# Will this change to a Trainium2 kernel pass its check?

The kernel runs 3 model parts in a row (persimmon, moonl, qwen317) on the 8 cores of one Trainium2 chip. It is written with Tile and Bass and kept as a source tree under src/, which a build step joins into one file. The check builds it, runs it in the instruction-level simulator with the race detector on, and compares the outputs with a reference. The source before the change passes.

## The change

~~~diff
--- a/src/common/places.py
+++ b/src/common/places.py
@@ -9,7 +9,7 @@
     "source": _const(9248, 96), "vec_rows": _const(1632, 256), "vec_raw": _const(1888, 32), "vec_down": _const(1920, 64), "pick_i": _const(2848, 1152),
     "stats": (160 / 1024, *((2144 + 160 * i) / 1024 for i in range(4))),
     "rows": _const(4000, 4096),
-    "b_up_row": _const(4000, 2048), "gb": _const(6048, 1024), "products": (0.5, 7072 / 1024, 7584 / 1024), "products_next": _const(12192, 512), "mixed": (0.25, W + 126.5, W + 126.75), "inverse": (1 / 32, W + 127, W + 127 + 1 / 32), "kind": _const(1984, 128), "rank": _const(2112, 32),
+    "b_up_row": _const(4000, 2048), "gb": _const(6048, 1024), "products": (0.5, 7072 / 1024, 7584 / 1024), "products_next": _const(12192, 512), "b_v": (1, W + 127.125), "mixed": (0.25, W + 126.5, W + 126.75), "inverse": (1 / 32, W + 127, W + 127 + 1 / 32), "kind": _const(1984, 128), "rank": _const(2112, 32),
     "b_up_kinds": _const(16800, 64), "root_kinds": _const(16864, 32),
     "x_own": _const(8096, 4096),
     "q_raw": _const(8096, 1024), "q_raw_row": _const(9472, 1024), "own_row": _const(9120, 64), "head": _const(9184, 32), "head_block": _const(9216, 32),
--- a/src/persimmon/attention.py
+++ b/src/persimmon/attention.py
@@ -4,7 +4,7 @@
 from src.common.types import ALU, BF, CORES, ENGINES, F32, P
 from src.persimmon import config as c
 from src.persimmon import heads, ln1, oproj, qkv, start
-BEHIND, AHEAD = 2, 2
+BEHIND, AHEAD, LATE = 2, 2, 2
 def scores(ctx, plan, i, h, ring):
     nc, n = ctx.nc, 128 * (i + 1)
     s = ring.next([P, max(n, 512)], F32)
@@ -43,7 +43,7 @@
         def divide():
             for n, (_, one) in enumerate((first, second)):
                 nc.vector.reciprocal(inverse[:, n : n + 1], one[:, 1:2])
-            nc.vector.tensor_tensor(rows[:], out[:], inverse[:].unsqueeze(2).broadcast_to([P, 2, c.HEAD]), ALU.mult)
+                nc.vector.scalar_tensor_tensor(rows[:, n, :], out[:, n, :], inverse[:, n : n + 1], plan.b_v[:, h + n, :], ALU.mult, ALU.add)
         return divide
     def send_next():
         i, h, rows = mixed.pop(0)
@@ -51,12 +51,15 @@
         turn.blocks(ctx, out[:].unsqueeze(1), rows[:].rearrange("p n d -> p (n d)"), 0, 1)
         return lambda on: evac.copy(ctx, plan.send[:, :, h // 2, i, :], out[:].rearrange("p (s j) -> p s j", j=16), on=on)
     with ctx.tc.manual_schedule(engines=ENGINES | {mybir.EngineType.Pool}):
-        turned = start.run(ctx, plan)
+        turned, project, stats = start.run(ctx, plan), None, None
         for i in range(c.TILES):
-            project = qkv.Project(ctx, plan, i + AHEAD, ps_qk, ps_v) if i + AHEAD < c.TILES else None
-            stats = ln1.Moments(ctx, plan, i + AHEAD + 1) if i + AHEAD + 1 < c.TILES else None
-            turns = heads.Turn(ctx, plan, project) if project else None
             for h in range(c.MY_HEADS):
+                step = (c.MY_HEADS * i + h - LATE) % c.MY_HEADS
+                if step == 0:
+                    tile = (c.MY_HEADS * i + h - LATE) // c.MY_HEADS + AHEAD
+                    project = qkv.Project(ctx, plan, tile, ps_qk, ps_v) if tile < c.TILES else None
+                    stats = ln1.Moments(ctx, plan, tile + 1) if tile + 1 < c.TILES else None
+                    turns = heads.Turn(ctx, plan, project) if project else None
                 n, p, one = 128 * (i + 1), ctx.tile("p", [P, c.TOKENS], BF), ctx.tile("one", [P, 4], F32)
                 s = scores(ctx, plan, i, h, one_bank if n <= 512 else two_banks)
                 send = send_next() if mixed and not project else None
@@ -72,39 +75,38 @@
                     divide()
                 if keep and on_dve:
                     keep("dve")
-                if stats and h < 2:
-                    stats.take(2 * h, 2 * h + 2)
-                elif stats and h == 2:
-                    normed = ln1.rows(ctx, plan, i + AHEAD + 1, moments)
-                elif project and h == 3:
+                if stats and step < 2:
+                    stats.take(2 * step, 2 * step + 2)
+                elif stats and step == 2:
+                    normed = ln1.rows(ctx, plan, tile + 1, moments)
+                elif project and step == 3:
                     turns.dve_norm()
-                elif i == c.TILES - 3 and h == 0:
+                elif i == c.TILES - 3 and step == 0:
                     minus = oproj.shift(ctx, plan)
                     late()
                 softmax.exp(ctx, p[:, :n], s[:, :n], one)
+                if h == 3 and i + 1 < c.TILES:
+                    qkv.transpose(ctx, plan, i + 1, turned[i + 1], ps_m if project else ps_v)
                 if project:
-                    if h == 2:
+                    if step == 2:
                         turns.act_square()
-                    project.quarter(h)
-                if h == 2:
-                    if project:
+                    project.quarter(step)
+                    if step == 2:
                         turns.dve_sum()
-                    if i + 1 < c.TILES:
-                        qkv.transpose(ctx, plan, i + 1, turned[i + 1], ps_m if project else ps_v)
-                if stats and h == 1:
+                if stats and step == 1:
                     moments = stats.root()
-                if stats and h > 1:
-                    ln1.transpose(ctx, plan, i + AHEAD + 1, normed, h - 2, ps_ln, "act")
-                if project and h == 2:
+                if stats and step > 1:
+                    ln1.transpose(ctx, plan, tile + 1, normed, step - 2, ps_ln, "act")
+                if project and step == 2:
                     turns.act_root()
-                if project and h == 3:
+                if project and step == 3:
                     turned[project.i] = turns.pool_turn(nc.gpsimd)
                     project.keep_v()
                 if project and mixed:
                     send_next()("act")
                 if project and len(turned_p) > 1:
                     mix_next()()
-                if not project and (i, h) != (c.TILES - 2, 2):
+                if not project and i > c.TILES - 3 and (i, h) != (c.TILES - 2, 3):
                     warm.pe(ctx, 1, plan.w_o[0][:, 0, :], 1)
         oproj.unit(ctx, plan, minus, 1)
         for on in ("act", "dve"):
--- a/src/persimmon/qkv.py
+++ b/src/persimmon/qkv.py
@@ -22,6 +22,10 @@
         cols = slice(self.lo, self.hi)
         self.ctx.nc.tensor.matmul(self.ps[0:32], self.ctx.const.ident[0:1, 0:32], self.plan.b_qkv[:, cols], start=False, stop=True)
         evac.copy(self.ctx, self.plan.bias[:, cols, :], self.ps[:], on=on)
+def spread_v_bias(ctx, plan, bank):
+    ps, plan.b_v = ctx.mem.bank("b_v", [P, c.MY_HEADS, c.HEAD], F32, bank), ctx.tile("b_v", [P, c.MY_HEADS, c.HEAD], F32)
+    ctx.nc.tensor.matmul(ps[:], ctx.const.ones[:], plan.bias[:, 2, :], start=True, stop=True)
+    evac.copy(ctx, plan.b_v[:], ps[:], on="act")
 class Project:
     def __init__(self, ctx, plan, i, ps_qk, ps_v):
         self.ctx, self.plan, self.i = ctx, plan, i
@@ -30,14 +34,13 @@
         (lo, hi), tokens = PARTS[part], slice(128 * self.i, 128 * self.i + 128)
         for k in blocks:
             self.ctx.nc.tensor.matmul((self.qk, self.v)[part][:], self.plan.h[:, k, tokens], self.plan.w_qkv[:, lo:hi, k, :],
-                                      start=k == 0, stop=False)
-    def bias(self, part):
-        lo, hi = PARTS[part]
-        self.ctx.nc.tensor.matmul((self.qk, self.v)[part][:], self.ctx.const.ones[:], self.plan.bias[:, lo:hi, :], start=False, stop=True)
+                                      start=k == 0, stop=part == 1 and k == c.KT - 1)
+    def bias(self):
+        self.ctx.nc.tensor.matmul(self.qk[:], self.ctx.const.ones[:], self.plan.bias[:, 0:2, :], start=False, stop=True)
     def quarter(self, n):
         self.blocks(n // 2, range(8 * (n % 2), 8 * (n % 2) + 8))
-        if n % 2:
-            self.bias(n // 2)
+        if n == 1:
+            self.bias()
     def keep_v(self):
         evac.copy(self.ctx, self.plan.v[:, self.i, :], self.v[:, 0, :], on="act")
 def transpose(ctx, plan, i, rows, ps_t):
--- a/src/persimmon/start.py
+++ b/src/persimmon/start.py
@@ -47,7 +47,7 @@
     scale(V, 6, 16, "dve")
     second = qkv.Project(ctx, plan, 1, ps_qk, ps_v)
     second.blocks(QK, range(4))
-    first.bias(QK)
+    first.bias()
     turns = [heads.Turn(ctx, plan, project) for project in (first, second)]
     turns[0].act_square()
     turns[0].dve_sum()
@@ -56,7 +56,7 @@
     turns[0].dve_norm()
     turned[0] = turns[0].pool_turn(nc.gpsimd)
     second.blocks(QK, range(4, 16))
-    second.bias(QK)
+    second.bias()
     bias = qkv.Bias(ctx, plan, V, 6)
     bias.blocks(range(16))
     bias.finish("act")
@@ -67,14 +67,13 @@
     turns[1].dve_sum()
     turns[1].act_root()
     turns[1].dve_norm()
-    first.bias(V)
     first.keep_v()
     transpose(2, 0, "act")
     transpose(2, 1, "dve")
     qkv.transpose(ctx, plan, 0, turned[0], Banks(ctx, "turn", [7]))
     turned[1] = turns[1].pool_turn(nc.gpsimd)
     second.blocks(V, range(16))
-    second.bias(V)
+    qkv.spread_v_bias(ctx, plan, 4)
     second.keep_v()
     return turned
 
~~~

## Review

The diff delays projection by LATE = 2 heads in src/persimmon/attention.py and adds the V bias in divide() through plan.b_v. This look, taken from that hunk, asks which rings of PSUM banks the loop declares.

~~~text
$ cat -n src/persimmon/attention.py | sed -n '1,80p'
1	from concourse import mybir
2	from src.common import evac, softmax, turn, warm
3	from src.common.arena import Banks
4	from src.common.types import ALU, BF, CORES, ENGINES, F32, P
5	from src.persimmon import config as c
6	from src.persimmon import heads, ln1, oproj, qkv, start
7	BEHIND, AHEAD = 2, 2
8	def scores(ctx, plan, i, h, ring):
9	    nc, n = ctx.nc, 128 * (i + 1)
10	    s = ring.next([P, max(n, 512)], F32)
11	    for a in range(0, n, 512):
12	        b = min(a + 512, n)
13	        nc.tensor.matmul(s[:, a:b], plan.qT[:, h, 128 * i : 128 * i + 128], plan.kT[:, h // 2, a:b], start=True, stop=b < n)
14	    nc.tensor.matmul(s[:, n - 128 : n], ctx.const.ident[:], ctx.const.mask[:], start=False, stop=True)
15	    return s
16	def turn_p(ctx, i, p, ps_t):
17	    ps, pT = ps_t.next([P, c.TILES, P], BF), ctx.tile("pT", [P, c.TILES, P], BF)
18	    turn.blocks(ctx, ps, p, 0, i + 1)
19	    return pT, lambda on: evac.copy(ctx, pT[:, : i + 1, :], ps[:, : i + 1, :], on=on)
20	def run(ctx, plan, late, begin_next):
21	    nc = ctx.nc
22	    plan.qT, plan.kT = ctx.tile("qT", [P, c.MY_HEADS, c.TOKENS], BF), ctx.tile("kT", [P, c.PAIRS, c.TOKENS], BF)
23	    nc.vector.memset(plan.qT[:], 0.0)
24	    plan.v = ctx.tile("v", [P, c.TILES, c.MY_COLS], BF)
25	    plan.send = ctx.tile("mix_out", [P, CORES, c.PAIRS, c.TILES, 16], BF)
26	    plan.h = ctx.tile("h", [P, c.KT, c.TOKENS], BF)
27	    ps_qk, ps_v, ps_t, ps_m = (Banks(ctx, name, [bank]) for name, bank in (("qk", 0), ("v", 1), ("turn", 6), ("mix", 7)))
28	    ps_t2 = Banks(ctx, "turn", [0, 6])
29	    one_bank, two_banks, ps_ln = Banks(ctx, "s", [2, 3, 4]), Banks(ctx, "s2", [2, 4]), Banks(ctx, "ln1", [5])
30	    waiting, turned_p, mixed = [], [], []
31	    def turn_next(ring):
32	        i, h, p, one = waiting.pop(0)
33	        pT, keep = turn_p(ctx, i, p, ring)
34	        turned_p.append((i, h, pT, one))
35	        return keep
36	    def mix_next():
37	        (i, h, *first), (_, _, *second) = turned_p.pop(0), turned_p.pop(0)
38	        out, inverse, rows = ps_m.next([P, 2, c.HEAD], F32), ctx.tile("inverse", [P, 2], F32), ctx.tile("mixed", [P, 2, c.HEAD], BF)
39	        for n, (pT, _) in enumerate((first, second)):
40	            for k in range(i + 1):
41	                nc.tensor.matmul(out[:, n, :], pT[:, k, :], plan.v[:, k, 64 * (h + n) : 64 * (h + n) + 64], start=k == 0, stop=k == i)
42	        mixed.append((i, h, rows))
43	        def divide():
44	            for n, (_, one) in enumerate((first, second)):
45	                nc.vector.reciprocal(inverse[:, n : n + 1], one[:, 1:2])
46	            nc.vector.tensor_tensor(rows[:], out[:], inverse[:].unsqueeze(2).broadcast_to([P, 2, c.HEAD]), ALU.mult)
47	        return divide
48	    def send_next():
49	        i, h, rows = mixed.pop(0)
50	        out = ps_m.next([P, P], BF)
51	        turn.blocks(ctx, out[:].unsqueeze(1), rows[:].rearrange("p n d -> p (n d)"), 0, 1)
52	        return lambda on: evac.copy(ctx, plan.send[:, :, h // 2, i, :], out[:].rearrange("p (s j) -> p s j", j=16), on=on)
53	    with ctx.tc.manual_schedule(engines=ENGINES | {mybir.EngineType.Pool}):
54	        turned = start.run(ctx, plan)
55	        for i in range(c.TILES):
56	            project = qkv.Project(ctx, plan, i + AHEAD, ps_qk, ps_v) if i + AHEAD < c.TILES else None
57	            stats = ln1.Moments(ctx, plan, i + AHEAD + 1) if i + AHEAD + 1 < c.TILES else None
58	            turns = heads.Turn(ctx, plan, project) if project else None
59	            for h in range(c.MY_HEADS):
60	                n, p, one = 128 * (i + 1), ctx.tile("p", [P, c.TOKENS], BF), ctx.tile("one", [P, 4], F32)
61	                s = scores(ctx, plan, i, h, one_bank if n <= 512 else two_banks)
62	                send = send_next() if mixed and not project else None
63	                divide = mix_next() if not project and len(turned_p) > 1 else None
64	                keep, on_dve = turn_next(ps_t if project else ps_t2) if len(waiting) >= BEHIND else None, not project and h % 2
65	                if keep and not on_dve:
66	                    keep("act")
67	                waiting.append((i, h, p, one))
68	                softmax.top(ctx, s[:, :n], one)
69	                if send:
70	                    send("dve")
71	                if divide:
72	                    divide()
73	                if keep and on_dve:
74	                    keep("dve")
75	                if stats and h < 2:
76	                    stats.take(2 * h, 2 * h + 2)
77	                elif stats and h == 2:
78	                    normed = ln1.rows(ctx, plan, i + AHEAD + 1, moments)
79	                elif project and h == 3:
80	                    turns.dve_norm()
~~~

Those lines show the rings: qk on bank 0, v on 1, turn on 6 and on [0, 6], mix on 7, scores on [2, 3, 4] and [2, 4], ln1 on 5; while project is None, turns may take bank 0. From the same hunk, this look asks what the rest of the loop and the drain after it do, and which iteration shift() and late() fall in.

~~~text
$ cat -n src/persimmon/attention.py | sed -n '80,135p'
80	                    turns.dve_norm()
81	                elif i == c.TILES - 3 and h == 0:
82	                    minus = oproj.shift(ctx, plan)
83	                    late()
84	                softmax.exp(ctx, p[:, :n], s[:, :n], one)
85	                if project:
86	                    if h == 2:
87	                        turns.act_square()
88	                    project.quarter(h)
89	                if h == 2:
90	                    if project:
91	                        turns.dve_sum()
92	                    if i + 1 < c.TILES:
93	                        qkv.transpose(ctx, plan, i + 1, turned[i + 1], ps_m if project else ps_v)
94	                if stats and h == 1:
95	                    moments = stats.root()
96	                if stats and h > 1:
97	                    ln1.transpose(ctx, plan, i + AHEAD + 1, normed, h - 2, ps_ln, "act")
98	                if project and h == 2:
99	                    turns.act_root()
100	                if project and h == 3:
101	                    turned[project.i] = turns.pool_turn(nc.gpsimd)
102	                    project.keep_v()
103	                if project and mixed:
104	                    send_next()("act")
105	                if project and len(turned_p) > 1:
106	                    mix_next()()
107	                if not project and (i, h) != (c.TILES - 2, 2):
108	                    warm.pe(ctx, 1, plan.w_o[0][:, 0, :], 1)
109	        oproj.unit(ctx, plan, minus, 1)
110	        for on in ("act", "dve"):
111	            turn_next(ps_t2)(on)
112	            if mixed:
113	                send_next()("dve")
114	            mix_next()()
115	        send_next()("dve")
116	        begin_next()
~~~

The new spread_v_bias takes bank 4 in src/persimmon/start.py, and the printed lines of attention.py put bank 4 in both scores rings. This look, from the start.py hunk, asks which banks the prologue gives to transposes, V projection and bias, and where plan.bias is produced before the new matmul.

~~~text
$ cat -n src/persimmon/start.py | sed -n '1,80p'
1	from src.common import warm
2	from src.common.arena import Banks
3	from src.common.types import BF, P
4	from src.persimmon import config as c
5	from src.persimmon import heads, ln1, qkv
6	QK, V = 0, 1
7	def run(ctx, plan):
8	    nc, ring = ctx.nc, Banks(ctx, "ln1", [4, 5])
9	    ps_qk, ps_v = Banks(ctx, "qk", [0, 2]), Banks(ctx, "v", [1, 3])
10	    plan.w_qkv, plan.bias = ctx.tile("w_qkv", [P, 3, c.KT, c.MY_COLS], BF), ctx.tile("bias", [P, 3, c.MY_COLS], BF)
11	    plan.b_col = ctx.tile("b_col", [P, c.KT, 32], BF)
12	    nc.vector.memset(plan.b_col[:], 0.0)
13	    scale = lambda part, lo, hi, on: qkv.scale(ctx, plan, part, range(lo, hi), on)
14	    transpose = lambda i, half, on: ln1.transpose(ctx, plan, i, normed[i], half, ring, on)
15	    stats, normed, turned = [ln1.Moments(ctx, plan, i) for i in range(3)], {}, {}
16	    vectors = heads.turn_rows(ctx, plan.rows[:], 7)
17	    warm.pe(ctx, 2, plan.xs[0][0][:, :512], 3)
18	    stats[0].take(0, 4)
19	    moments = stats[0].root()
20	    heads.take_vectors(ctx, vectors)
21	    nc.scalar.copy(plan.b_col[:, :, 0:1], vectors[:, :, 1:2])
22	    stats[1].take(0, 1)
23	    normed[0] = ln1.rows(ctx, plan, 0, moments)
24	    stats[1].take(1, 4)
25	    transpose(0, 0, "act")
26	    transpose(0, 1, "dve")
27	    rows = heads.turn_rows(ctx, plan.raw_rows[:], 7)
28	    warm.pe(ctx, 2, plan.xs[0][0][:, :512], 3)
29	    normed[1] = ln1.rows(ctx, plan, 1, stats[1].root())
30	    scale(QK, 0, 4, "dve")
31	    transpose(1, 0, "act")
32	    transpose(1, 1, "dve")
33	    first, bias = qkv.Project(ctx, plan, 0, ps_qk, ps_v), qkv.Bias(ctx, plan, QK, 6)
34	    bias.blocks(range(4))
35	    first.blocks(QK, range(4))
36	    heads.spread_gains(ctx, plan, 3)
37	    for lo in (4, 8, 12):
38	        scale(QK, lo, lo + 3, "dve")
39	        scale(QK, lo + 3, lo + 4, "act")
40	        bias.blocks(range(lo, lo + 4))
41	        first.blocks(QK, range(lo, lo + 4))
42	        if lo == 4:
43	            heads.take_angles(ctx, plan, rows)
44	            heads.tables(ctx, plan)
45	            ctx.const.causal(ctx)
46	    bias.finish("act")
47	    scale(V, 6, 16, "dve")
48	    second = qkv.Project(ctx, plan, 1, ps_qk, ps_v)
49	    second.blocks(QK, range(4))
50	    first.bias(QK)
51	    turns = [heads.Turn(ctx, plan, project) for project in (first, second)]
52	    turns[0].act_square()
53	    turns[0].dve_sum()
54	    turns[0].act_root()
55	    scale(V, 0, 6, "act")
56	    turns[0].dve_norm()
57	    turned[0] = turns[0].pool_turn(nc.gpsimd)
58	    second.blocks(QK, range(4, 16))
59	    second.bias(QK)
60	    bias = qkv.Bias(ctx, plan, V, 6)
61	    bias.blocks(range(16))
62	    bias.finish("act")
63	    stats[2].take(0, 4)
64	    normed[2] = ln1.rows(ctx, plan, 2, stats[2].root())
65	    first.blocks(V, range(16))
66	    turns[1].act_square()
67	    turns[1].dve_sum()
68	    turns[1].act_root()
69	    turns[1].dve_norm()
70	    first.bias(V)
71	    first.keep_v()
72	    transpose(2, 0, "act")
73	    transpose(2, 1, "dve")
74	    qkv.transpose(ctx, plan, 0, turned[0], Banks(ctx, "turn", [7]))
75	    turned[1] = turns[1].pool_turn(nc.gpsimd)
76	    second.blocks(V, range(16))
77	    second.bias(V)
78	    second.keep_v()
79	    return turned
~~~

The prologue gives bank 4 to the ln1 ring and attention.py gives it to scores; spread_v_bias follows bias.finish for V. Hazards so far: bytes under b_v, bank 4, the moved shift() and late(), turned slots, operand shapes. This look, from the diff's places.py hunk, asks the value of W and who lies at W + 127.125.

~~~text
$ cat -n src/common/places.py | sed -n '1,62p'
1	SBUF_KB = 207.5
2	W, A = 16.5, 145.0
3	def _const(byte, size):
4	    return (size / 1024, byte / 1024)
5	CONST = {
6	    "ident": _const(0, 256), "mask": _const(256, 256), "ones": _const(512, 256), "pick": _const(768, 32),
7	    "first_rows": _const(8096, 4096),
8	    "vec": _const(800, 480), "eps": (32 / 1024, 1280 / 1024, 1312 / 1024), "own16": _const(1344, 32), "own": _const(1376, 192),
9	    "source": _const(9248, 96), "vec_rows": _const(1632, 256), "vec_raw": _const(1888, 32), "vec_down": _const(1920, 64), "pick_i": _const(2848, 1152),
10	    "stats": (160 / 1024, *((2144 + 160 * i) / 1024 for i in range(4))),
11	    "rows": _const(4000, 4096),
12	    "b_up_row": _const(4000, 2048), "gb": _const(6048, 1024), "products": (0.5, 7072 / 1024, 7584 / 1024), "products_next": _const(12192, 512), "mixed": (0.25, W + 126.5, W + 126.75), "inverse": (1 / 32, W + 127, W + 127 + 1 / 32), "kind": _const(1984, 128), "rank": _const(2112, 32),
13	    "b_up_kinds": _const(16800, 64), "root_kinds": _const(16864, 32),
14	    "x_own": _const(8096, 4096),
15	    "q_raw": _const(8096, 1024), "q_raw_row": _const(9472, 1024), "own_row": _const(9120, 64), "head": _const(9184, 32), "head_block": _const(9216, 32),
16	    "table": _const(12192, 3072), "swing": _const(15264, 1536),
17	    "m_turn_k": _const(12192, 512), "m_turn_q": _const(12704, 512), "m_cs": _const(13216, 256),
18	    "spread": _const(7840, 256), "q_table": _const(13472, 2048), "of_batch": _const(15520, 1024),
19	}
20	PERSIMMON = {
21	    "w_qk_in": (4, *(W + 24 + 4 * n for n in range(4))), "w_v_in": (4, W + 40, W + 44), "w_qkv": (24, W),
22	    "w_o": (16, *(W + 24 + 16 * a for a in range(4))),
23	    "w_up": (16, *(W + 88.5 + 16 * m for m in range(2))),
24	    "w_down": (8, W, W + 8, W + 16, W + 120.5),
25	    "h": (24, A), "b_qkv": (1.5, A + 59.5), "bias": (1.5, W + 124.5), "moments": (1 / 32, 1568 / 1024, 1600 / 1024, 2784 / 1024, 2816 / 1024), "b_col": (1, A + 57),
26	    "x_half": (2, W + 88.5, W + 90.5), "x": (4, *(W + 92.5 + 4 * i for i in range(5))), "n1": (4, *(W + 112.5 + 4 * i for i in range(3))),
27	    "qT": (6, A + 24), "kT": (3, A + 30), "v": (3, A + 33), "sq": (2, A + 36), "qn": (2, A + 38, A + 40), "turned": (1, A + 42, A + 43),
28	    "tmp": (2, A + 44), "p": (1.5, A + 47, A + 48.5, A + 50), "pT": (1.5, A + 51.5, A + 53, A + 54.5),
29	    "one": (1 / 32, *(A + 56 + i / 32 for i in range(15))), "mix_out": (3, A + 56.5), "mix_in": (3, A + 59.5),
30	    "cs": (0.375, A + 46), "gain_swap": (0.125, A + 46.375), "gains": (0.25, A + 46.5), "gain_row": (0.25, A + 46.75),
31	    "shift": (1 / 32, A + 56.5 - 1 / 32), "minus_mean": (0.21875, A + 46.6875), "unit": (0.1875, A + 46.5),
32	    "sq2": (3, A + 51), "x1_hi": (3, A + 56.5), "x1_lo": (3, A + 32), "mean2": (0.375, A + 45), "root2": (0.375, A + 45.375),
33	    "rank_values": (0.375, A + 45.75), "rank_rounded": (0.1875, A + 46.125), "rank_all": (1.5, A + 36), "root_col": (1 / 32, A + 55.75, A + 55.75 + 1 / 32),
34	    "x1": (8, A + 24), "h2": (3.1875, A + 24), "h2_all": (6, A, A + 6, A + 12, A + 18),
35	    "hid": (12, A + 39), "relu": (1.5, A + 51, A + 52.5, A + 54), "y0": (4, A + 51),
36	    "part": (6, A + 56, A + 32), "arrived": (6, *(A + 6 * a for a in range(4))),
37	}
38	MOONL = {
39	    "m_w_q": (54, W + 24), "m_w_kv": (10.5, W + 78),
40	    "m_w_lift": (18, W + 88.5), "m_w_kT": (9, W + 106.5),
41	    "m_w_o": (12, W, W + 12, A + 39),
42	    "m_w_gu": (24, W + 24), "m_w_down": (12, W + 48),
43	    "m_n1": (3, W + 115.5), "m_h": (2, W + 118.5), "m_lat_own": (1, W + 120.5), "m_lat": (5, A), "m_latT": (5, A + 5),
44	    "m_qT": (2, A + 10), "m_rot": (1.5, A + 12), "m_t1": (3, A + 13.5), "m_t2": (3, W + 121.5), "m_rotT": (1.875, W + 124.5),
45	    "m_qL": (5.75, A + 32), "m_p": (1.25, A + 56, A + 57.25, A + 58.5), "m_pT": (2, A + 18, A + 20), "m_mixL": (5.75, A + 24),
46	    "m_mixT": (2, A + 30), "m_one": (1 / 32, *(A + 55 + i / 32 for i in range(16))), "m_sq": (1, A + 38),
47	    "m_x3": (6, A + 32), "m_h3": (2, A), "m_sqT": (2, A + 2), "m_x3_hi": (2, A + 4), "m_x3_lo": (2, A + 6), "m_root": (0.5, A + 8), "m_h3_all": (3.75, *(W + 60 + 3.75 * b for b in range(4))), "m_root_all": (2.5, W + 125.5),
48	    "m_root_halves": (0.3125, A + 9.03125), "m_root_col": (1 / 32, A + 15.25),
49	    "m_hid": (5, A + 44), "m_hid_last": (0.125, A + 15), "m_th": (1.25, A + 10, A + 11.25), "m_gate": (1.25, A + 12.5, A + 13.75),
50	    "m_part": (3, W + 60, W + 63, A + 55, A + 58, W + 66), "m_arrived": (3, A, A + 3, A + 6, A + 16, A + 19), "m_y1": (3, W + 116, W + 107),
51	}
52	QWEN = {
53	    "k_past": (4, A + 10, W + 106.5, W + 84, W + 110.5), "v_past": (16, W),
54	    "q_kT": (8, W + 16, A + 24), "q_w_qkv": (16, W + 88.5), "q_w_o": (8, W + 76),
55	    "q_x_own": (0.75, A + 9.25), "q_mine": (1 / 32, A + 9), "q_over": (0.0625, A + 15.3125, A + 15.375), "q_eps_rows": (0.5, A + 13.9375), "q_eps": (1 / 32, A + 15.28125), "q_xT_own": (0.375, W + 119), "q_xT": _const(4000, 3072), "q_yT": (0.375, W + 119.5),
56	    "q_sqT": (3, W + 121), "q_h": (1, W + 31), "q_halves": (1, W + 32), "q_part": (1, W + 35), "q_arrived": (4, A + 39), "q_y2": (1, W + 44), "q_one": (0.125, W + 45),
57	    "q_qk": (1, W + 45.125), "q_u": (1, W + 46.125), "q_t": (1, W + 28), "q_sq2": (1, W + 29), "q_qkv": (0.75, W + 30),
58	    "q_qm": (1, A + 10), "q_p": (1, A + 11), "q_pT": (1, A + 12), "q_dot": (0.5, A + 13), "q_fresh": (0.0625, A + 13.5),
59	    "q_mix": (0.1875, A + 13.625),
60	}
61	PLACES = CONST | PERSIMMON | MOONL | QWEN
~~~

W is 16.5 and A 145.0: b_v covers W + 127.125 to W + 128.125, below A; inverse ends at W + 127.0625, while w_down's slot at W + 120.5 (8 KB) and m_root_all (W + 125.5, 2.5 KB) overlap b_v. From the Banks import, this look asks how src/common/arena.py orders overlapping places, slots and banks.

~~~text
$ cat -n src/common/arena.py | sed -n '1,75p'
1	from contextlib import ExitStack
2	from src.common.places import PLACES, SBUF_KB
3	KB = 1024
4	BANK = 2 * KB
5	SIZE = {"bfloat16": 2, "float32": 4}
6	class Arena:
7	    def __init__(self, tc):
8	        self.stack, self.count, self.turns = ExitStack(), 0, {}
9	        self.sb = self.stack.enter_context(tc.sbuf_pool(name="arena", bufs=1))
10	        self.ps = self.stack.enter_context(tc.psum_pool(name="banks", bufs=1))
11	    def _tag(self, name):
12	        self.count += 1
13	        return f"{name}_{self.count}"
14	    def tile(self, name, shape, dtype):
15	        size, *slots = PLACES[name]
16	        turn = self.turns[name] = self.turns.get(name, -1) + 1
17	        offset, need = int(slots[turn % len(slots)] * KB), SIZE[dtype.name]
18	        for n in shape[1:]:
19	            need *= n
20	        assert need <= size * KB and offset + need <= SBUF_KB * KB and offset % 32 == 0, (name, need, size, offset)
21	        return self.sb.tile(shape, dtype, name=name, tag=self._tag(name), offset=offset)
22	    def bank(self, name, shape, dtype, bank):
23	        return self.ps.tile(shape, dtype, name=name, tag=self._tag(name), offset=bank * BANK)
24	    def close(self):
25	        self.stack.close()
26	class Banks:
27	    def __init__(self, ctx, name, banks):
28	        self.mem, self.name, self.banks, self.turn = ctx.mem, name, list(banks), 0
29	    def next(self, shape, dtype):
30	        bank = self.banks[self.turn % len(self.banks)]
31	        self.turn += 1
32	        return self.mem.bank(self.name, shape, dtype, bank)
~~~

The printed places show that b_v shares bytes with w_down and m_root_all, and that w_o slots lie at W + 24 onward, apart from b_v. From those names and from late and begin_next in attention.py, this look asks where w_down, w_o, m_root_all, late and begin_next are used over src.

~~~text
$ grep -rnE '"w_down"|"w_o"|"m_root_all"|late\b|begin_next|"w_up"|"x"|"x_half"|"turned"|"shift"|TILES *=|attention\.run|TOKENS *=' src
src/moonl/config.py:6:TILES = TOKENS // 128
src/moonl/config.py:10:MY_TOKENS = TILES * OWN
src/moonl/oproj.py:21:    plan.root_all = ctx.tile("m_root_all", [P, CORES, n], F32)
src/schedule.py:41:    attention.run(ctx, plan, lambda: loads.up(ctx, plan), ahead_of_the_mix)
src/schedule.py:87:    m_attention.run(ctx, plan)
src/common/places.py:22:    "w_o": (16, *(W + 24 + 16 * a for a in range(4))),
src/common/places.py:23:    "w_up": (16, *(W + 88.5 + 16 * m for m in range(2))),
src/common/places.py:24:    "w_down": (8, W, W + 8, W + 16, W + 120.5),
src/common/places.py:26:    "x_half": (2, W + 88.5, W + 90.5), "x": (4, *(W + 92.5 + 4 * i for i in range(5))), "n1": (4, *(W + 112.5 + 4 * i for i in range(3))),
src/common/places.py:27:    "qT": (6, A + 24), "kT": (3, A + 30), "v": (3, A + 33), "sq": (2, A + 36), "qn": (2, A + 38, A + 40), "turned": (1, A + 42, A + 43),
src/common/places.py:31:    "shift": (1 / 32, A + 56.5 - 1 / 32), "minus_mean": (0.21875, A + 46.6875), "unit": (0.1875, A + 46.5),
src/common/places.py:47:    "m_x3": (6, A + 32), "m_h3": (2, A), "m_sqT": (2, A + 2), "m_x3_hi": (2, A + 4), "m_x3_lo": (2, A + 6), "m_root": (0.5, A + 8), "m_h3_all": (3.75, *(W + 60 + 3.75 * b for b in range(4))), "m_root_all": (2.5, W + 125.5),
src/persimmon/config.py:6:TILES = TOKENS // 128
src/persimmon/config.py:11:MY_TOKENS = TILES * OWN
src/persimmon/attention.py:20:def run(ctx, plan, late, begin_next):
src/persimmon/attention.py:83:                    late()
src/persimmon/attention.py:116:        begin_next()
src/persimmon/loads.py:8:        plan.xs[i] = [ctx.tile("x" if pieces == 1 else "x_half", [P, width], BF) for _ in range(pieces)]
src/persimmon/loads.py:47:    plan.w_o = columns(ctx, "persimmon_w_o", "w_o", [P, c.KT, 512], 4, "(k p) c -> p k c")
src/persimmon/loads.py:49:    plan.w_up = columns(ctx, "persimmon_w_up", "w_up", [P, c.KT, 512], 2, "(k p) c -> p k c")
src/persimmon/loads.py:51:    plan.w_down = columns(ctx, "persimmon_w_down", "w_down", [P, c.HT, 512], 4, "(k p) c -> p k c")
src/persimmon/heads.py:63:        tmp, out = ctx.tile("tmp", [P, 2, 256], F32), ctx.tile("turned", [P, 512], BF)
src/persimmon/oproj.py:9:    plan.shift, minus = ctx.tile("shift", [n, 2], F32), ctx.tile("minus_mean", [n, n + 2], BF)
~~~

The arena places each tile at an explicit offset under its own tag, so overlaps fall to Tile; attention.run receives late as loads.up from src/schedule.py line 41, and w_down and w_up load in src/persimmon/loads.py. This look asks where loads.up stands against the other loads and what ahead_of_the_mix does.

~~~text
$ cat -n src/schedule.py | sed -n '14,74p'
14	from src.persimmon import attention, down, heads, ln2, loads, oproj, up
15	from src.persimmon import config as p
16	from src.persimmon.plan import Plan as Persimmon
17	from src.qwen317 import attention as q_attention
18	from src.qwen317 import heads as q_heads
19	from src.qwen317 import loads as q_loads
20	from src.qwen317 import out, take
21	from src.qwen317.plan import Plan as Qwen
22	def persimmon(ctx, plan, after):
23	    loads.x(ctx, plan, (0,), 2)
24	    loads.x(ctx, plan, (1,))
25	    loads.vectors(ctx, plan)
26	    loads.qkv(ctx, plan)
27	    loads.x(ctx, plan, (2, 3, 4, 5))
28	    heads.load_rows(ctx, plan)
29	    ctx.const.first(ctx)
30	    loads.biases(ctx, plan)
31	    loads.own_rows(ctx, plan)
32	    ctx.const.load_later(ctx)
33	    loads.bias_up(ctx, plan)
34	    loads.o(ctx, plan)
35	    def ahead_of_the_mix():
36	        ctx.const.later(ctx)
37	        oproj.begin(ctx, plan)
38	        ln2.kinds(ctx, plan)
39	        ln2.products(ctx, plan, 1)
40	        warm.pe(ctx, 4, plan.w_o[0][:, 0, :], 4)
41	    attention.run(ctx, plan, lambda: loads.up(ctx, plan), ahead_of_the_mix)
42	    ctx.stage()
43	    oproj.receive(ctx, plan)
44	    ln2.run(ctx, plan)
45	    ctx.stream.hold(plan.hg_arrived)
46	    loads.down(ctx, plan)
47	    m_loads.q(ctx, after)
48	    up.run(ctx, plan)
49	    m_loads.lift(ctx, after)
50	    ctx.stage()
51	    m_loads.tables(ctx, after)
52	    q_loads.masks(ctx, later := Qwen())
53	    q_loads.table_rows(ctx, later)
54	    plan.outputs = [exchange.Publish(ctx, f"0_{n}", 0, columns, [(0, p.TILES)]) for n, columns in enumerate(((0, m.WIDTH), (m.WIDTH, p.WIDTH)))]
55	    plan.link = exchange.Link(ctx, "publish_0", *([output.flat] for output in plan.outputs))
56	    finish = down.run(ctx, plan, lambda a: moonl_begins(ctx, plan, after, a), lambda a: load_ahead(ctx, plan, after, later, a))
57	    ctx.stage()
58	    return finish, later
59	def load_ahead(ctx, before, plan, later, a):
60	    if a:
61	        before.outputs[0].send(before.link, 0, before.y, a - 1, latent.CHUNKS)
62	    if a in (1, 2):
63	        ctx.stream.hold(before.sent[a])
64	        m_loads.o(ctx, plan, a - 1)
65	    if a == 1:
66	        latent.open_exchange(ctx, plan)
67	        m_loads.turn_lift(ctx, plan)
68	        q_loads.tables(ctx, later)
69	def moonl_begins(ctx, before, plan, a):
70	    plan.y0 = before.y
71	    if a < latent.CHUNKS:
72	        latent.squares(ctx, plan, a)
73	    if a == latent.CHUNKS - 1:
74	        latent.norm(ctx, plan)
~~~

The grep named src/persimmon/loads.py lines 8, 47, 49 and 51 as the places where x, w_o, w_up and w_down are allocated. This look asks which live tiles the bytes of each load cover, w_up over x being one.

~~~text
$ cat -n src/persimmon/loads.py | sed -n '1,56p'
1	import concourse.bass as bass
2	from src.common.stream import small
3	from src.common.types import BF, OWN, P
4	from src.persimmon import config as c
5	def x(ctx, plan, tiles, pieces=1):
6	    width = c.WIDTH // pieces
7	    for i in tiles:
8	        plan.xs[i] = [ctx.tile("x" if pieces == 1 else "x_half", [P, width], BF) for _ in range(pieces)]
9	        for n, tile in enumerate(plan.xs[i]):
10	            ctx.stream.load(tile, (tile[:], ctx.ins["persimmon_x"][128 * i : 128 * i + 128, width * n : width * n + width]))
11	def vectors(ctx, plan):
12	    plan.rows = ctx.tile("rows", [2, c.WIDTH], BF)
13	    for n, name in enumerate(("g_a", "b_a")):
14	        small(ctx, plan.rows[n : n + 1, :], ctx.ins[f"persimmon_{name}"].unsqueeze(0), "sync")
15	def own_rows(ctx, plan):
16	    pid, n = ctx.nc.sync.partition_id(), c.MY_TOKENS
17	    plan.x = ctx.tile("x_own", [n + 2, c.WIDTH], BF)
18	    ctx.nc.gpsimd.memset(plan.x[n:, :], 1.0)
19	    small(ctx, plan.x[n : n + 1, :], ctx.ins["persimmon_b_o"].unsqueeze(0), "sync")
20	    for i in range(c.TILES):
21	        small(ctx, plan.x[OWN * i : OWN * i + OWN, :], ctx.ins["persimmon_x"][bass.ds(pid * OWN + 128 * i, OWN), :], "sync")
22	def qkv(ctx, plan):
23	    plan.w_in = []
24	    for names, count in (("qk", 4), ("v", 2)):
25	        pieces, step = [], c.KT // count
26	        for n in range(count):
27	            w = ctx.tile(f"w_{names}_in", [P, len(names), step, c.MY_COLS], BF)
28	            ctx.stream.load(w, *((w[:, a], ctx.ins[f"persimmon_w_{name}"].rearrange("(p k) c -> p k c", p=P)[:, step * n : step * n + step, :])
29	                                 for a, name in enumerate(names)))
30	            pieces.append(w)
31	        plan.w_in.append(pieces)
32	def biases(ctx, plan):
33	    plan.b_qkv = ctx.tile("b_qkv", [1, 3, c.MY_COLS], BF)
34	    for n, name in enumerate("qkv"):
35	        small(ctx, plan.b_qkv[:, n, :], ctx.ins[f"persimmon_b_{name}"].unsqueeze(0), "gpsimd")
36	def bias_up(ctx, plan):
37	    plan.b_up = ctx.tile("b_up_row", [1, c.MY_HIDDEN], BF)
38	    small(ctx, plan.b_up[:], ctx.ins["persimmon_b_up"].unsqueeze(0), "gpsimd")
39	def columns(ctx, weight, name, shape, count, order):
40	    tiles = []
41	    for a in range(count):
42	        tile, width = ctx.tile(name, shape, BF), shape[-1]
43	        ctx.stream.rows(tile, ctx.ins[weight][:, width * a : width * a + width], order=order)
44	        tiles.append(tile)
45	    return tiles
46	def o(ctx, plan):
47	    plan.w_o = columns(ctx, "persimmon_w_o", "w_o", [P, c.KT, 512], 4, "(k p) c -> p k c")
48	def up(ctx, plan):
49	    plan.w_up = columns(ctx, "persimmon_w_up", "w_up", [P, c.KT, 512], 2, "(k p) c -> p k c")
50	def down(ctx, plan):
51	    plan.w_down = columns(ctx, "persimmon_w_down", "w_down", [P, c.HT, 512], 4, "(k p) c -> p k c")
~~~

The two w_up slots of places.py start at W + 88.5 and lie over x, x_half and the first two n1 slots, and w_down loads after attention.run in schedule.py, behind the hold on hg_arrived; whether Tile orders it with b_v those lines do not show. From the diff's src/persimmon/qkv.py hunk, this look asks for shapes, bank use and evacuation engines there.

~~~text
$ cat -n src/persimmon/qkv.py | sed -n '1,60p'
1	from src.common import evac, turn
2	from src.common.types import BF, F32, P
3	from src.persimmon import config as c
4	PARTS = ((0, 2), (2, 3))
5	def raw(plan, part, k):
6	    step = c.KT // len(plan.w_in[part])
7	    return plan.w_in[part][k // step][:, :, k % step, :]
8	def scale(ctx, plan, part, blocks, on):
9	    lo, hi = PARTS[part]
10	    for k in blocks:
11	        evac.copy(ctx, plan.w_qkv[:, lo:hi, k, :], raw(plan, part, k), ctx.const.col("persimmon_g_a", k), on=on)
12	class Bias:
13	    def __init__(self, ctx, plan, part, bank):
14	        self.ctx, self.plan, self.part, (self.lo, self.hi) = ctx, plan, part, PARTS[part]
15	        self.ps = ctx.mem.bank("bias", [P, self.hi - self.lo, c.MY_COLS], F32, bank)
16	    def blocks(self, blocks):
17	        for k in blocks:
18	            g = k % 4
19	            self.ctx.nc.tensor.matmul(self.ps[32 * g : 32 * g + 32], self.plan.b_col[:, k, :], raw(self.plan, self.part, k),
20	                                      start=k < 4, stop=g > 0 and k >= c.KT - 4)
21	    def finish(self, on):
22	        cols = slice(self.lo, self.hi)
23	        self.ctx.nc.tensor.matmul(self.ps[0:32], self.ctx.const.ident[0:1, 0:32], self.plan.b_qkv[:, cols], start=False, stop=True)
24	        evac.copy(self.ctx, self.plan.bias[:, cols, :], self.ps[:], on=on)
25	class Project:
26	    def __init__(self, ctx, plan, i, ps_qk, ps_v):
27	        self.ctx, self.plan, self.i = ctx, plan, i
28	        self.qk, self.v = ps_qk.next([P, 2, c.MY_COLS], F32), ps_v.next([P, 1, c.MY_COLS], F32)
29	    def blocks(self, part, blocks):
30	        (lo, hi), tokens = PARTS[part], slice(128 * self.i, 128 * self.i + 128)
31	        for k in blocks:
32	            self.ctx.nc.tensor.matmul((self.qk, self.v)[part][:], self.plan.h[:, k, tokens], self.plan.w_qkv[:, lo:hi, k, :],
33	                                      start=k == 0, stop=False)
34	    def bias(self, part):
35	        lo, hi = PARTS[part]
36	        self.ctx.nc.tensor.matmul((self.qk, self.v)[part][:], self.ctx.const.ones[:], self.plan.bias[:, lo:hi, :], start=False, stop=True)
37	    def quarter(self, n):
38	        self.blocks(n // 2, range(8 * (n % 2), 8 * (n % 2) + 8))
39	        if n % 2:
40	            self.bias(n // 2)
41	    def keep_v(self):
42	        evac.copy(self.ctx, self.plan.v[:, self.i, :], self.v[:, 0, :], on="act")
43	def transpose(ctx, plan, i, rows, ps_t):
44	    ps, cols = ps_t.next([P, 4, P], BF), slice(128 * i, 128 * i + 128)
45	    turn.blocks(ctx, ps, rows, 0, 4)
46	    evac.copy(ctx, plan.kT[:, :, cols], ps[:, 2:4, :], on="act")
47	    for par, on in enumerate(("act", "dve")):
48	        half = slice(64 * par, 64 * par + 64)
49	        evac.copy(ctx, plan.qT[half, par::2, cols], ps[half, 0:2, :], on=on)
~~~

In qkv.py, transpose evacuates on act and dve; start.py puts Bias for V in bank 6; in the diff, spread_v_bias pairs a [P, 4, 64] output with a [P, 256] operand. From that, and from plan.b_v and scalar_tensor_tensor in the diff, this look asks whether Plan restricts attributes and who else uses such calls and fixed banks.

~~~text
$ grep -rnE '__slots__|dataclass|scalar_tensor_tensor|mem\.bank\(|class Plan|gains\b|minus_mean|"unit"|matmul\(.*(ones|own)' src
src/qwen317/plan.py:1:class Plan:
src/qwen317/loads.py:65:    nc, wide, raw = ctx.nc, ctx.mem.bank("q_raw", [c.ROWS, 4, c.HEAD], F32, 7), ctx.tile("q_raw", [c.ROWS, 4, c.HEAD], BF)
src/qwen317/loads.py:67:    nc.tensor.matmul(wide[:], ctx.const.ones[0:1, :], plan.raw_row[:], start=True, stop=True)
src/qwen317/loads.py:70:        nc.vector.scalar_tensor_tensor(plan.table[:, n, 0, :], raw[:, 0, :], factor, raw[:, 2 + n, :], ALU.mult, ALU.mult)
src/qwen317/loads.py:73:            nc.vector.scalar_tensor_tensor(plan.table[:, n, 1, lo : lo + 64], raw[:, 1, lo : lo + 64], factor * (2 * half - 1),
src/qwen317/take.py:8:    nc, mine = ctx.nc, ctx.mem.bank("q_mine", [P, 1], F32, 1)
src/qwen317/take.py:9:    nc.tensor.matmul(mine[:], ctx.const.ones[OWN, :], plan.source[OWN, 16:17], start=True, stop=True)
src/qwen317/take.py:15:    nc.vector.scalar_tensor_tensor(plan.residual[:], plan.residual[:], factor[:], over[:].unsqueeze(1).broadcast_to([P, BLOCKS, c.BATCH]),
src/qwen317/take.py:23:            nc.tensor.matmul(ps[:, b, :], w_down[:, k, cols], hid[:, k, :], start=k == 0, stop=k == count - 1)
src/qwen317/take.py:25:    nc.vector.scalar_tensor_tensor(own[:], ps[:], 0.5, plan.residual[:], ALU.mult, ALU.add)
src/qwen317/take.py:36:    gains = ctx.const.cols("qwen317_g_a", c.KT)
src/qwen317/take.py:39:                                gains[:, lo:hi].unsqueeze(2).broadcast_to([P, hi - lo, c.BATCH]), ALU.mult)
src/qwen317/take.py:45:    rows, column = ctx.tile("q_eps_rows", [1, 2, c.ROWS], BF), ctx.mem.bank("q_eps", [c.ROWS, 1], F32, 1)
src/qwen317/take.py:54:        nc.tensor.matmul(column[:], rows[:, k, :], ctx.const.ones[0:1, 0:1], start=k == 0, stop=k == 1)
src/qwen317/take.py:60:        nc.tensor.matmul(sums[:], plan.squares[:, k % BLOCKS, :], ctx.const.ones[:, 0:1], start=k == 0, stop=k == c.KT - 1)
src/qwen317/heads.py:22:    nc.vector.scalar_tensor_tensor(qk[:, 0, :], ps[:, 0, :], plan.head[:, 0:1], u[:, 0, :], ALU.mult, ALU.add)
src/moonl/down.py:19:                last = nc.tensor.matmul(y[:], plan.hid[:, k, i].rearrange("p r j -> p (r j)"), plan.w_down[:, k, cols],
src/moonl/down.py:46:            ctx.nc.vector.scalar_tensor_tensor(rows[lo:hi, cols], y[lo:hi, :], plan.root_col[lo:hi, :], plan.x3[lo:hi, cols], ALU.mult, ALU.add)
src/moonl/plan.py:1:class Plan:
src/moonl/up.py:46:        s.add("mid", nc.vector.scalar_tensor_tensor(gate[:], th[:], 1.0, gate[:], ALU.add, ALU.mult))
src/moonl/attention.py:17:    nc.tensor.matmul(s[:, n - 128 : n], plan.own[:].rearrange("p a j -> p (a j)"), ctx.const.mask[:], start=False, stop=True)
src/moonl/oproj.py:7:    nc, n, y = ctx.nc, c.MY_TOKENS, ctx.mem.bank("m_x3T", [P, STEP, c.MY_TOKENS], F32, 4 + b)
src/moonl/oproj.py:19:    total, plan.root = ctx.mem.bank("m_ss", [P, n], F32, 1), ctx.tile("m_root", [P, n], F32)
src/moonl/oproj.py:24:            nc.tensor.matmul(total[:], ctx.const.ones[:], sq[:, m, :], start=m == 0, stop=m == c.KT - 1)
src/moonl/oproj.py:44:    nc, n, turned = ctx.nc, c.MY_TOKENS, ctx.mem.bank("m_root", [c.MY_TOKENS, 1], F32, 1)
src/moonl/oproj.py:49:        nc.tensor.matmul(turned[:], halves[:, k, :], ctx.const.ones[0:1, 0:1], start=k == 0, stop=k == 1)
src/moonl/oproj.py:55:        self.banks = [ctx.mem.bank("m_x3", [n, 512], F32, bank) for bank in (0, 1)]
src/common/arena.py:32:        return self.mem.bank(self.name, shape, dtype, bank)
src/common/consts.py:61:        turned = ctx.mem.bank("vecT", [P, count + DOWN[1]], BF, 5)
src/common/places.py:30:    "cs": (0.375, A + 46), "gain_swap": (0.125, A + 46.375), "gains": (0.25, A + 46.5), "gain_row": (0.25, A + 46.75),
src/common/places.py:31:    "shift": (1 / 32, A + 56.5 - 1 / 32), "minus_mean": (0.21875, A + 46.6875), "unit": (0.1875, A + 46.5),
src/persimmon/down.py:15:                last = nc.tensor.matmul(y[:], plan.hid[:, k, i].rearrange("p r j -> p (r j)"), plan.w_down[a][:, k, :],
src/persimmon/down.py:27:    nc.vector.scalar_tensor_tensor(plan.y[:, cols], y[:], plan.scale[:], plan.x1[:, cols], ALU.mult, ALU.add)
src/persimmon/start.py:36:    heads.spread_gains(ctx, plan, 3)
src/persimmon/ln2.py:26:    nc, ps, rows = ctx.nc, ctx.mem.bank("products", [P, FOURTH], F32, bank), lambda a: slice(RANK * a, RANK * a + RANK)
src/persimmon/ln2.py:35:    nc.vector.scalar_tensor_tensor(plan.products[:], rounded[:], plan.rank[:, 3:4], ps[:], ALU.mult, ALU.add)
src/persimmon/ln2.py:44:    sums = [ctx.mem.bank("sum2", [P, n], F32, bank) for bank in (4, 5)]
src/persimmon/ln2.py:51:                nc.tensor.matmul(total[:], ctx.const.ones[:], values[:, m, :], start=m == 0, stop=m == c.KT - 1)
src/persimmon/ln2.py:54:            nc.vector.scalar_tensor_tensor(lo[:, m, :], ps[b][:, m - PARTS[b][0], :], ctx.const.b_down[:, m : m + 1], hi[:, m, :],
src/persimmon/ln2.py:74:        nc.vector.scalar_tensor_tensor(root[:], sums[1][:], 1.0 / c.WIDTH, root[:], ALU.mult, ALU.subtract)
(61 lines in all)
~~~

The [P, 4, 64] output of spread_v_bias meets a [P, 256] operand in the matmul of the diff. This look asks where the library defines matmul and scalar_tensor_tensor and which shape assertions on operands it states, since a mismatch of free dimensions could make the build refuse the kernel.

~~~text
$ grep -rnE 'def matmul\(|def scalar_tensor_tensor\(|assert .*(moving|rhs|free_size|num_elem|in1).*(shape|size|elem)|assert .*(shape|free).*(moving|rhs|in1)' lib/concourse
(library or docs, not printed)
~~~

The grep in src lists scalar_tensor_tensor with a PSUM operand and a column scalar in src/persimmon/down.py line 27; no __slots__ stands among the lines shown of a cut list. The grep in lib/concourse pointed to bass_primitives_rust.pyi, line 720 for matmul and 607 for scalar_tensor_tensor. This look asks what matmul requires of the shapes of output and moving operand.

~~~text
$ cat -n lib/concourse/bass_primitives_rust.pyi | sed -n '718,780p'
(library or docs, not printed)
~~~

The stub lines 720 to 731 gave types and no shape rule, so the pairing of a [P, 4, 64] output with a [P, 256] operand stays open. The printed lines close the order of stages, turned slots, banks 1, 4 and 7, and the bytes of b_v up to attention's end. What does the check on the changed kernel show?

## Verdict

1. The change runs projection, LN and turns two heads later, moves qkv.transpose to h == 3, and adds the V bias after division through b_v, 1 KB at W + 127.125.
2. Bytes: inverse ends at W + 127.0625 and b_v at W + 128.125, below A = W + 128.5. In schedule.py, w_down loads after attention.run and the hold, so the last divide precedes it; Tile likely orders that reuse.
3. Bank 4: start.py's ring [4, 5] gives it to transpose(2, 0), evacuated on act before spread_v_bias; scores use it at the third head. Program order has no backward wait.
4. Order: loads.x names six tiles. With g = 4i + h, tile t projects in g = 4t - 6 to 4t - 3; turned[t] comes at 4t - 3, is transposed at 4t - 1 and scored at 4t. Two turned slots suffice: turned[t + 2] comes at 4t + 5.
5. Pairs: both old and new switches to project = None fall on an even g (16, 18), so mix_next still pops pairs; the drain matches. Warm skips (4, 3), where bank 1 takes the transpose.
6. late() moves to g = 14; the last LN rows and transposes end at 13, so w_up's bytes over x and n1 are free.
7. Bias: softmax weights sum to one, so adding b_v after division equals the old sum up to rounding.
8. Open: the matmul shape pairing. Equal element counts likely suffice. As for oproj.shift, it keeps its place at step 0 of tile 5.

Forecast: passes.

## The check

~~~text
tile_stack_persimmon_moonl_qwen317.py: 46 modules, 1988 lines
Relative error of output 0 in the simulator: 3.794e-03
Relative error of output 1 in the simulator: 5.183e-03
Relative error of output 2 in the simulator: 5.485e-03
1 passed
~~~

## What the pass rests on

The check passed, with relative errors of 3.794e-03 to 5.485e-03, so the matmul pairing did no harm. The safety likely rests on where b_v lies, in bank 4 and at W + 127.125. This look asks which pages describe tiles at overlapping offsets, and when an earlier tile counts as released.

~~~text
$ grep -rnE 'overlap|offset=|released? (when|after|at|once)|last (use|access|reader)|tile slot' docs
(library or docs, not printed)
~~~

The places.py lines printed above put inverse at W + 127 and b_v 64 bytes past its end. From the explicit offset that src/common/arena.py passes to the pool, this look asks where lib/concourse/tile.py speaks of overlap, of release and of waiting for a slot.

~~~text
$ grep -rnE 'overlap|waiting for tile slot|release|offset:' lib/concourse/tile.py
(library or docs, not printed)
~~~

The grep in docs pointed to docs/trainium-docs/programming-models/02-tile.md, lines 48 to 61, on tiles placed by hand that may overlap, with waits added at a tile's first write; the grep of lib/concourse/tile.py showed no rule on offsets. This look asks what happens when an earlier tile is read after a later overlapping tile's first write.

~~~text
$ cat -n docs/trainium-docs/programming-models/02-tile.md | sed -n '44,74p'
(library or docs, not printed)
~~~

The page answered: where tiles placed with offset= overlap, the first write to a tile is held back until every tile that was written there before has been used for the last time; and the compile ends in a deadlock if one instruction reads a tile and writes a different tile on shared bytes. The printed places leave 64 bytes between inverse and b_v. What does the check show when b_v starts at W + 127, on the bytes of inverse?

The place of b_v at W + 127.125 keeps it clear of both inverse slots, which end at W + 127.0625, while b_v lives from src/persimmon/start.py to the last divide(). At W + 127 they share bytes. The first reciprocal into inverse then has to wait for the last use of b_v, but that use is a scalar_tensor_tensor that stands later on the same vector queue and itself reads inverse. Nothing can move first, so Tile's scheduler should refuse the build with a deadlock over a tile slot.

~~~diff
--- a/src/common/places.py
+++ b/src/common/places.py
@@ -9,7 +9,7 @@
     "source": _const(9248, 96), "vec_rows": _const(1632, 256), "vec_raw": _const(1888, 32), "vec_down": _const(1920, 64), "pick_i": _const(2848, 1152),
     "stats": (160 / 1024, *((2144 + 160 * i) / 1024 for i in range(4))),
     "rows": _const(4000, 4096),
-    "b_up_row": _const(4000, 2048), "gb": _const(6048, 1024), "products": (0.5, 7072 / 1024, 7584 / 1024), "products_next": _const(12192, 512), "b_v": (1, W + 127.125), "mixed": (0.25, W + 126.5, W + 126.75), "inverse": (1 / 32, W + 127, W + 127 + 1 / 32), "kind": _const(1984, 128), "rank": _const(2112, 32),
+    "b_up_row": _const(4000, 2048), "gb": _const(6048, 1024), "products": (0.5, 7072 / 1024, 7584 / 1024), "products_next": _const(12192, 512), "b_v": (1, W + 127), "mixed": (0.25, W + 126.5, W + 126.75), "inverse": (1 / 32, W + 127, W + 127 + 1 / 32), "kind": _const(1984, 128), "rank": _const(2112, 32),
     "b_up_kinds": _const(16800, 64), "root_kinds": _const(16864, 32),
     "x_own": _const(8096, 4096),
     "q_raw": _const(8096, 1024), "q_raw_row": _const(9472, 1024), "own_row": _const(9120, 64), "head": _const(9184, 32), "head_block": _const(9216, 32),
~~~

Likely a deadlock at the build: the first reciprocal into inverse should wait for the slot held by b_v, whose last reader stands behind it on the vector engine; the 8 cores should never run.

~~~text
tile_stack_persimmon_moonl_qwen317.py: 46 modules, 1988 lines
E   concourse.bass_interp.DeadlockException: Deadlock detected!
E   Tile w_up_1138 (needed by I-6593, InstRemoteWaitInc from src/common/stream.py:14) is waiting for a slot of tag 'w_up_226' of pool 'arena' (bufs=1); live tiles on the bytes of that tag's free slots: x_168.
E   Tile inverse_680 (needed by I-684, InstReciprocal from src/persimmon/attention.py:45) is waiting for a slot of tag 'inverse_111' of pool 'arena' (bufs=1); live tiles on the bytes of that tag's free slots: b_v_602.
E   If tiles on the same bytes must be live at the same time, give one of them other bytes, for example with offset= or a larger ring window.
Core 0 deadlocked waiting for tile slot w_up_1138 (space=SB, bytes=2097152, tag=Some("w_up_226_arena_95")) in I-6593
Core 0 deadlocked waiting for tile slot inverse_680 (space=SB, bytes=4096, tag=Some("inverse_111_arena_95")) in I-684
(cores stuck: [0]; every core's waits and its program are in check.log)
1 failed
~~~

## Why

In src/common/places.py, b_v at W + 127.125 starts 64 bytes past the end of the second inverse slot, and that version passed. spread_v_bias fills b_v before the loop; in attention.py, divide() writes inverse by reciprocals and reads b_v in the scalar_tensor_tensor that follows each. By 02-tile.md, where tiles placed with offset= overlap, Tile holds back the first write to one until those written before on its bytes have been used for the last time. With b_v at W + 127 the build deadlocked: the reciprocal at attention.py:45 waited for bytes of the live b_v, whose last read comes later on the same engine. Bank 4, the delay and late() were not varied alone.

In these runs the build passed when inverse shared bytes with no tile already written and still to be read, and deadlocked when it shared them with such a tile.

Read before the verdict: src/persimmon/attention.py:1-80, src/persimmon/attention.py:80-135, src/persimmon/start.py:1-80, src/common/places.py:1-62, src/common/arena.py:1-75, src/schedule.py:14-74, src/persimmon/loads.py:1-56, src/persimmon/qkv.py:1-60, lib/concourse/bass_primitives_rust.pyi:718-780.
